# Will this change to a Trainium2 kernel pass its check?

The kernel runs 3 model parts in a row (unet, mamba780, pythia1b) on the 8 cores of one Trainium2 chip. It is written with Tile and Bass and kept as a source tree under src/, which a build step joins into one file. The check builds it, runs it in the instruction-level simulator with the race detector on, and compares the outputs with a reference. The source before the change passes.

## The change

~~~diff
--- a/src/mamba/prep.py
+++ b/src/mamba/prep.py
@@ -1,7 +1,8 @@
 from concourse import mybir
-from src.common.norm import rsqrt
+from src.common.norm import rsqrt_act
+from src.common.tables import LOGS, preload
 from src.common.warm import busy
-from src.mamba.config import CH, EPS, OWN, POS
+from src.mamba.config import CH, OWN, POS
 from src.mamba.plan import G_A
 ALU = mybir.AluOpType
 ACT = mybir.ActivationFunctionType
@@ -11,6 +12,7 @@
     nc, a = k.nc, k.arena
     T, A, V = nc.tensor, nc.scalar, nc.vector
     y0, h, ss, rs, junk, col, res, ident = [a[f"y0.{i}"] for i in range(3)], *(a["ma." + n] for n in ("h", "ss", "rs", "junk", "col", "res")), a["ident"]
+    preload(k, LOGS)
     def squares(i):
         s.act.chain(A)
         s.act.up(A.activation(out=junk[:, 0:CUT], in_=y0[i][:, 0:CUT], func=ACT.Square, accum_out=ss[:, i, 0:1]))
@@ -50,26 +52,27 @@
     s.act.hold(V, squared)
     s.dve.chain(V)
     s.dve.up(V.tensor_reduce(out=rs[:, :], in_=ss[:, :, :], axis=mybir.AxisListType.X, op=ALU.add))
-    s.dve.hold(nc.gpsimd)
-    rsqrt(k, s, rs[:, :], rs[:, :], EPS, 1.0 / CH)
-    s.pool.owns(rs)
+    s.dve.hold(A)
+    rsqrt_act(k, s, rs[:, :], rs[:, :], 1.0 / CH)
+    s.act.owns(rs)
     keep(2)
     keep(3)
-    s.pe.hold(V, kept)
-    tail = a.half(RES)[:, 0:320].rearrange("p (c t) -> p c t", t=32)
-    s.dve.up(V.tensor_copy(out=res[:, 0:10, :], in_=tail[:, :, 8:32]))
-    s.dve.up(V.tensor_copy(out=res[:, 10:12, :], in_=tail[:, 0:2, 8:32]))
+    def residual():
+        s.pe.hold(V, kept)
+        tail = a.half(RES)[:, 0:320].rearrange("p (c t) -> p c t", t=32)
+        s.dve.up(V.tensor_copy(out=res[:, 0:10, :], in_=tail[:, :, 8:32]))
+        s.dve.up(V.tensor_copy(out=res[:, 10:12, :], in_=tail[:, 0:2, 8:32]))
     s.dve.owns(res, junk, ss)
     for c in (s.pe, s.act, s.dve):
         c.owns(*y0)
     s.pe.owns(ident)
     s.act.owns(col, junk, ss)
     s.dve.owns(col)
-    return [ready[c] for c in range(OWN)]
+    return [ready[c] for c in range(OWN)], residual
 def scale(k, s):
     nc, a = k.nc, k.arena
     V, T, dg, rs = nc.vector, nc.tensor, a["ma.dg"], a["ma.rs"]
-    s.pool.hold(V)
+    s.act.hold(V)
     for i in range(3):
         n = s.dve.up(V.tensor_scalar(out=dg[:, i, :], in0=a["eye"][:, :], scalar1=rs[:, i : i + 1], scalar2=None, op0=ALU.mult))
     s.dve.hold(T, n)
--- a/src/mamba/project.py
+++ b/src/mamba/project.py
@@ -70,7 +70,7 @@
             for head in (2 * m, 2 * m + 1):
                 decay.spread(k, s, head, ready, spent)
         gated, faded, zs, turned = {}, {}, [], {}
-        tiles = prep.run(k, s)
+        tiles, residual = prep.run(k, s)
         preload(k, SOFTPLUS)
         matmuls(wu, 128 * PUT, tiles)
         projected = decay.project(k, s)
@@ -81,6 +81,7 @@
         matmuls(wu, 128 * GET)
         keep()
         scale(x[:, 0, :])
+        residual()
         ready = split()
         convolve(PUT, True)
         scale(x[:, 1, :])
~~~

## Review

The change moves the rs square root from the pool queue to the scalar engine and delays two residual copies. What does prep.py order around rs, res and the y0 tiles?

~~~text
$ cat -n src/mamba/prep.py | sed -n '1,80p'
1	from concourse import mybir
2	from src.common.norm import rsqrt
3	from src.common.warm import busy
4	from src.mamba.config import CH, EPS, OWN, POS
5	from src.mamba.plan import G_A
6	ALU = mybir.AluOpType
7	ACT = mybir.ActivationFunctionType
8	RES, SCALE = 5, 6
9	CUT = 768
10	def run(k, s):
11	    nc, a = k.nc, k.arena
12	    T, A, V = nc.tensor, nc.scalar, nc.vector
13	    y0, h, ss, rs, junk, col, res, ident = [a[f"y0.{i}"] for i in range(3)], *(a["ma." + n] for n in ("h", "ss", "rs", "junk", "col", "res")), a["ident"]
14	    def squares(i):
15	        s.act.chain(A)
16	        s.act.up(A.activation(out=junk[:, 0:CUT], in_=y0[i][:, 0:CUT], func=ACT.Square, accum_out=ss[:, i, 0:1]))
17	        s.act.chain(A)
18	        s.act.up(A.activation(out=junk[:, 0:256], in_=y0[i][:, 0:256], func=ACT.Square, accum_out=ss[:, i, 1:2]))
19	        x = y0[i][:, CUT:1280]
20	        s.dve.chain(V)
21	        s.dve.up(V.scalar_tensor_tensor(out=junk[:, CUT:1280], in0=x, scalar=1.0, in1=x, op0=ALU.mult, op1=ALU.mult, accum_out=ss[:, i, 2:3]))
22	    for i in range(3):
23	        for c in range(10):
24	            at = 384 * (c % 2) + 128 * i
25	            ins = T.transpose(out=a.half(c // 2)[:, at : at + 128], in_=y0[i][:, 128 * c : 128 * c + 128], identity=ident[:, :])
26	        turned = s.pe.up(ins)
27	        if i < 2:
28	            busy(k, s, 3)
29	            squares(i)
30	    for c in range(10):
31	        ins = T.transpose(out=a.half(RES)[:, 32 * c : 32 * c + 32], in_=y0[2][96:128, 128 * c : 128 * c + 128], identity=ident[96:128, 96:128])
32	    kept, ready = s.pe.up(ins), {}
33	    busy(k, s, 2)
34	    squares(2)
35	    s.pe.hold(A, turned)
36	    s.pe.hold(V, turned)
37	    def keep(b):
38	        if b == 0:
39	            ready[0] = ready[1] = s.dve, s.dve.up(V.tensor_copy(out=h[:, 0:2, :], in_=a.half(0)[:, 0 : 2 * POS].rearrange("p (c t) -> p c t", t=POS)))
40	        for c in (2 * b, 2 * b + 1) if b else ():
41	            src, gain = a.half(b)[:, 384 * (c % 2) : 384 * (c % 2) + POS], col[:, G_A + c : G_A + c + 1]
42	            if b < 4:
43	                ready[c] = s.dve, s.dve.up(V.tensor_scalar(out=h[:, c, :], in0=src, scalar1=gain, scalar2=None, op0=ALU.mult))
44	            else:
45	                ready[c] = s.act, s.act.up(A.activation(out=h[:, c, :], in_=src, func=ACT.Copy, scale=gain))
46	    squared = s.act.n
47	    keep(4)
48	    keep(0)
49	    keep(1)
50	    s.act.hold(V, squared)
51	    s.dve.chain(V)
52	    s.dve.up(V.tensor_reduce(out=rs[:, :], in_=ss[:, :, :], axis=mybir.AxisListType.X, op=ALU.add))
53	    s.dve.hold(nc.gpsimd)
54	    rsqrt(k, s, rs[:, :], rs[:, :], EPS, 1.0 / CH)
55	    s.pool.owns(rs)
56	    keep(2)
57	    keep(3)
58	    s.pe.hold(V, kept)
59	    tail = a.half(RES)[:, 0:320].rearrange("p (c t) -> p c t", t=32)
60	    s.dve.up(V.tensor_copy(out=res[:, 0:10, :], in_=tail[:, :, 8:32]))
61	    s.dve.up(V.tensor_copy(out=res[:, 10:12, :], in_=tail[:, 0:2, 8:32]))
62	    s.dve.owns(res, junk, ss)
63	    for c in (s.pe, s.act, s.dve):
64	        c.owns(*y0)
65	    s.pe.owns(ident)
66	    s.act.owns(col, junk, ss)
67	    s.dve.owns(col)
68	    return [ready[c] for c in range(OWN)]
69	def scale(k, s):
70	    nc, a = k.nc, k.arena
71	    V, T, dg, rs = nc.vector, nc.tensor, a["ma.dg"], a["ma.rs"]
72	    s.pool.hold(V)
73	    for i in range(3):
74	        n = s.dve.up(V.tensor_scalar(out=dg[:, i, :], in0=a["eye"][:, :], scalar1=rs[:, i : i + 1], scalar2=None, op0=ALU.mult))
75	    s.dve.hold(T, n)
76	    for i in range(3):
77	        ins = T.matmul(a.bank[SCALE][:, 128 * i : 128 * i + 128], lhsT=a["ones32"][:, :], rhs=dg[:, i, :], start=True, stop=True)
78	    n = s.pe.up(ins)
79	    def evacuate():
80	        s.pe.hold(V, n)
~~~

The diff shows project.py calling prep.run and later residual() after scale of x block 0. What does project.py run between these two points, and on which engines?

~~~text
$ cat -n src/mamba/project.py | sed -n '1,80p'
1	from concourse import mybir
2	from src.common.pe import group
3	from src.common.tables import EXP, SILU, SOFTPLUS, preload
4	from src.mamba import decay, mix, plan, prep
5	from src.mamba.config import GET, OWN, POS, PUT, TAPS, VAL
6	ALU = mybir.AluOpType
7	ACT = mybir.ActivationFunctionType
8	PROJ, FIRST = (0, 1), 7
9	SLOT = {PUT: 1, GET: 2, 0: 0}
10	def run(k):
11	    nc, a = k.nc, k.arena
12	    T, A, V, col = nc.tensor, nc.scalar, nc.vector, a["ma.col"]
13	    h, wu, wz, R, x, acc, uc, sg, link, fade, diag, up = (a["ma." + n] for n in ("h", "wu", "wz", "R", "x", "acc", "uc", "sg", "link", "fade", "diag", "up"))
14	    with k.sections.open("ma.project") as s:
15	        banks, freed, mixed, soft, spent = [], [], {}, {}, []
16	        def matmuls(w, at, tiles=None):
17	            n = len(banks)
18	            bank = a.bank[PROJ[n % 2] if n else FIRST]
19	            if n >= 2:
20	                s.dve.hold(T, freed[n - 2])
21	            for c in range(OWN):
22	                if tiles:
23	                    line, count = tiles[c]
24	                    line.hold(T, count)
25	                ins = T.matmul(bank[:, 0:POS], lhsT=w[:, c, at : at + 128], rhs=h[:, c, :], start=c == 0, stop=c == OWN - 1)
26	            banks.append((bank[:, 0:POS], s.pe.up(ins)))
27	        def scale(out):
28	            bank, n = banks[len(freed)]
29	            s.pe.hold(V, n)
30	            freed.append(s.dve.up(V.tensor_tensor(out=out, in0=bank, in1=R[:, :], op=ALU.mult)))
31	        def convolve(m, scaled=False):
32	            u, out, tap = x[:, len(mixed) % 2, :], acc[:, SLOT[m], :], lambda j: col[:, plan.tap(m, j) : plan.tap(m, j) + 1]
33	            if not scaled:
34	                s.dve.hold(V, list(mixed.values())[-2])
35	                scale(u)
36	            s.dve.hold(V, freed[len(mixed)])
37	            s.dve.up(V.tensor_scalar(out=out, in0=u, scalar1=tap(3), scalar2=None, op0=ALU.mult))
38	            for back in (1, 2, 3):
39	                s.dve.chain(V)
40	                mixed[m] = s.dve.up(V.scalar_tensor_tensor(out=out[:, back:], in0=u[:, 0 : POS - back], scalar=tap(3 - back), in1=out[:, back:], op0=ALU.mult, op1=ALU.add))
41	        def convolve_pe(m, bank):
42	            s.dve.hold(T, freed[2 + m])
43	            at = TAPS * (m - 1)
44	            turned[m] = bank[:, 0:POS], s.pe.up(group(T, bank[:, 0:POS], ((diag[:, at + j, :], up[:, m - 1, j : j + POS]) for j in range(TAPS))))
45	        def soften(m):
46	            if m in turned:
47	                src, n = turned[m]
48	                s.pe.hold(A, n)
49	            else:
50	                src = acc[:, SLOT[m], :]
51	                s.dve.hold(A, mixed[m])
52	            soft[m] = s.act.up(A.activation(out=uc[:, m, :], in_=src, func=ACT.Silu))
53	        def gates(m):
54	            s.dve.hold(A, zs[m])
55	            gated[m] = s.act.up(A.activation(out=sg[:, m, :], in_=sg[:, m, :], func=ACT.Silu))
56	        def links():
57	            s.act.hold(T, soft[GET])
58	            b0, b1 = a.bank[4], a.bank[5]
59	            s.act.hold(T, spent[-1])
60	            for i, out in enumerate((b0[:, 0:POS], b1[:, 0:256], b1[:, 256:384])):
61	                ins = T.matmul(out, lhsT=uc[:, PUT, 128 * i : 128 * i + 128], rhs=uc[:, GET, 128 * i : POS], start=True, stop=True)
62	            s.pe.hold(A, s.pe.up(ins))
63	            s.act.up(A.copy(out=link[:, 0:384], in_=b0[:, 0:384]))
64	            s.act.up(A.copy(out=link[:, 384:768], in_=b1[:, 0:384]))
65	            return s.act.n
66	        def fades(m):
67	            for head in (2 * m, 2 * m + 1):
68	                faded[head] = s.dve.up(V.tensor_tensor(out=fade[:, head, :], in0=fade[:, head, :], in1=link[:, :], op=ALU.mult))
69	        def spread(m):
70	            for head in (2 * m, 2 * m + 1):
71	                decay.spread(k, s, head, ready, spent)
72	        gated, faded, zs, turned = {}, {}, [], {}
73	        tiles = prep.run(k, s)
74	        preload(k, SOFTPLUS)
75	        matmuls(wu, 128 * PUT, tiles)
76	        projected = decay.project(k, s)
77	        keep = prep.scale(k, s)
78	        ready = decay.steps(k, s, projected)
79	        preload(k, EXP)
80	        split = decay.turn(k, s, decay.sums(k, s, ready))
~~~

The diff places residual() near line 83 of project.py. What follows that point in the same function, and does anything there read res or reuse the half named RES?

~~~text
$ cat -n src/mamba/project.py | sed -n '81,140p'
81	        matmuls(wu, 128 * GET)
82	        keep()
83	        scale(x[:, 0, :])
84	        ready = split()
85	        convolve(PUT, True)
86	        scale(x[:, 1, :])
87	        matmuls(wu, 0)
88	        spread(0)
89	        convolve(GET, True)
90	        matmuls(wu, 128)
91	        spread(1)
92	        convolve(0)
93	        matmuls(wu, 256)
94	        s.pe.done(wu)
95	        spread(2)
96	        scale(up[:, 0, 3 : 3 + POS])
97	        scale(up[:, 1, 3 : 3 + POS])
98	        preload(k, SILU)
99	        soften(PUT)
100	        soften(GET)
101	        matmuls(wz, 0)
102	        matmuls(wz, 128)
103	        linked = links()
104	        convolve_pe(1, a.bank[3])
105	        soften(0)
106	        soften(1)
107	        s.act.hold(T, linked)
108	        convolve_pe(2, a.bank[5])
109	        scale(sg[:, 0, :])
110	        zs.append(freed[-1])
111	        s.act.hold(V, linked)
112	        mix.turn(k, s, 0, soft, faded, fades)
113	        soften(2)
114	        scale(sg[:, 1, :])
115	        zs.append(freed[-1])
116	        mix.turn(k, s, 1, soft, faded, fades)
117	        matmuls(wz, 256)
118	        s.pe.done(wz, h)
119	        mix.heads(k, s, 0, faded)
120	        mix.turn(k, s, 2, soft, faded, fades)
121	        mix.heads(k, s, 1, faded)
122	        scale(sg[:, 2, :])
123	        zs.append(freed[-1])
124	        for m in range(VAL):
125	            gates(m)
126	        mix.heads(k, s, 2, faded)
127	        for m in range(VAL):
128	            mix.gate(k, s, m, gated)
129	        s.dve.owns(up)
130	        s.pe.owns(diag, up, a["ma.wdt"], a["ones"], a["ones32"], a["upto"], a["eye"], a["sel"], a["mask"], a["ident"])
131	        s.act.owns(col)
132	        s.dve.owns(a["ma.na"], a["ma.per"], a["ma.rs"], a["ma.skip"], a["eye"], R, x, link, col)
133	        s.act.owns(link)
134	        s.all_own(acc, uc, sg, fade, *(a["ma." + n] for n in ("dt", "dta", "d3", "dg", "nrun", "R3", "run", "lo", "vd", "y", "y2", "yg")), *a.bank)
~~~

The diff imports rsqrt_act in place of rsqrt from src/common/norm.py. What do both functions compute, on which engine, and how is EPS applied in each?

~~~text
$ cat -n src/common/norm.py | sed -n '1,70p'
1	from concourse import mybir
2	ALU = mybir.AluOpType
3	ACT = mybir.ActivationFunctionType
4	def rsqrt(k, s, out, src, eps, scale=None):
5	    P = k.nc.gpsimd
6	    n, w = out.shape[0], out.free_size()
7	    first, op = (0.0, ALU.max) if scale is None else (scale, ALU.mult)
8	    s.pool.up(P.tensor_scalar(out=out, in0=src, scalar1=first, scalar2=eps, op0=op, op1=ALU.add))
9	    s.pool.chain(P)
10	    power = k.arena["power"]
11	    s.pool.owns(power)
12	    return s.pool.up(P.tensor_tensor(out=out, in0=out, in1=power[0:n, 0:w], op=ALU.pow))
13	def rsqrt_act(k, s, out, src, scale):
14	    A, eps = k.nc.scalar, k.arena["eps5"]
15	    s.act.up(A.activation(out=out, in_=src, func=ACT.Ln, bias=eps[0 : out.shape[0], :], scale=scale))
16	    s.act.chain(A)
17	    s.act.owns(eps)
18	    return s.act.up(A.activation(out=out, in_=out, func=ACT.Exp, scale=-0.5))
~~~

These lines show the rsqrt pair moving from gpsimd to the scalar engine with tile eps5. Five hazards open: the RES half against later bank writers, kept copies held late, act waits in scale, tables after LOGS, and the life of eps5 and res. The residual copies now come after decay.project, decay.steps and decay.sums. Which banks do those functions in decay.py write, and on which counts do they wait?

~~~text
$ cat -n src/mamba/decay.py | sed -n '1,80p'
1	from concourse import mybir
2	from src.common.pe import group
3	from src.common.pe import turn as turn_tiles
4	from src.mamba.config import OWN, POS, SEG
5	ALU = mybir.AluOpType
6	ACT = mybir.ActivationFunctionType
7	DT, COL, ROW = 2, 3, 2
8	PAIRS = ((4, 5), (6, 7))
9	def project(k, s):
10	    a, T = k.arena, k.nc.tensor
11	    for i in range(3):
12	        ins = group(T, a.bank[DT][:, 6 * i : 6 * i + 6], ((a["ma.h"][:, c, 128 * i : 128 * i + 128], a["ma.wdt"][:, c, :]) for c in range(OWN)))
13	    return s.pe.up(ins)
14	def steps(k, s, projected):
15	    nc, a = k.nc, k.arena
16	    V, dt, dta = nc.vector, a["ma.dt"], a["ma.dta"]
17	    bank, flat = a.bank[DT], dt[:, :, :].rearrange("p i h -> p (i h)")
18	    s.pe.hold(V, projected)
19	    for i in range(3):
20	        s.dve.up(V.scalar_tensor_tensor(out=dt[:, i, :], in0=bank[:, 6 * i : 6 * i + 6], scalar=a["ma.rs"][:, i : i + 1], in1=a["ma.per"][:, 12:18], op0=ALU.mult, op1=ALU.add))
21	    s.dve.hold(nc.scalar)
22	    s.act.hold(V, s.act.up(nc.scalar.activation(out=flat, in_=flat, func=ACT.Softplus)))
23	    rate, d3 = a["ma.na"][:, :].unsqueeze(1).to_broadcast([128, 3, 6]), a["ma.d3"]
24	    s.dve.up(V.tensor_tensor(out=dta[:, :, :], in0=dt[:, :, :], in1=rate, op=ALU.mult))
25	    s.dve.chain(V)
26	    for term in range(3):
27	        ready = s.dve.up(V.tensor_copy(out=d3[:, :, 6 * term : 6 * term + 6], in_=dta[:, :, :]))
28	        s.dve.chain(V)
29	        if term < 2:
30	            s.dve.up(V.tensor_tensor(out=dta[:, :, :], in0=dta[:, :, :], in1=d3[:, :, 6 * term : 6 * term + 6], op=ALU.subtract))
31	            s.dve.chain(V)
32	    return ready
33	def sums(k, s, ready):
34	    nc, a = k.nc, k.arena
35	    T, V, d3, upto, nrun, col = nc.tensor, nc.vector, a["ma.d3"], a["upto"], a["ma.nrun"], a.bank[COL]
36	    s.dve.hold(T, ready)
37	    for i in range(3):
38	        terms = ((upto if r == i else a["ones"], d3[:, r, 6 * term : 6 * term + 6]) for r in range(i + 1) for term in range(3))
39	        ins = group(T, col[:, 6 * i : 6 * i + 6], ((lhs[:, :], rhs) for lhs, rhs in terms))
40	    s.pe.hold(V, s.pe.up(ins))
41	    return s.dve.up(V.tensor_scalar_mul(nrun[:, :, :].rearrange("p i h -> p (i h)"), col[:, 0:18], -1.0))
42	def turn(k, s, ready):
43	    nc, a = k.nc, k.arena
44	    T, V, R3, row = nc.tensor, nc.vector, a["ma.R3"], a.bank[ROW]
45	    s.dve.hold(T, ready)
46	    n = s.pe.up(turn_tiles(T, row, (a["ma.nrun"][:, i, :] for i in range(3)), a["eye"][:, :]))
47	    rest, lo, minus = a["ma.run"], a["ma.lo"], row[0:6, 0:POS]
48	    def split():
49	        s.pe.hold(V, n)
50	        s.dve.up(V.tensor_scalar_mul(R3[0:6, :], minus, -1.0))
51	        s.dve.chain(V)
52	        s.dve.up(V.scalar_tensor_tensor(out=rest[:, :], in0=minus, scalar=-1.0, in1=R3[0:6, :], op0=ALU.mult, op1=ALU.subtract))
53	        s.dve.chain(V)
54	        s.dve.up(V.tensor_copy(out=lo[:, :], in_=rest[:, :]))
55	        s.dve.chain(V)
56	        s.dve.up(V.tensor_copy(out=R3[32:38, :], in_=lo[:, :]))
57	        return s.dve.up(V.tensor_tensor(out=R3[64:70, :], in0=rest[:, :], in1=lo[:, :], op=ALU.subtract))
58	    return split
59	def spread(k, s, h, ready, spent):
60	    nc, a = k.nc, k.arena
61	    T, A, R3, sel = nc.tensor, nc.scalar, a["ma.R3"], a["sel"]
62	    s.dve.hold(T, ready)
63	    if h >= 2:
64	        s.act.hold(T, spent[h - 2])
65	    banks = [a.bank[b] for b in PAIRS[h % 2]]
66	    marks = []
67	    for i in range(3):
68	        n, out = POS - 128 * i, banks[0][:, 0:POS] if i == 0 else banks[1][:, 256 * (i - 1) : 256 * (i - 1) + POS - 128 * i]
69	        T.matmul(out, lhsT=sel[:, h, :], rhs=R3[:, 128 * i : POS], start=True, stop=False)
70	        ins = T.matmul(out[:, 0:128], lhsT=a["ident"][:, :], rhs=a["mask"][:, :], start=False, stop=True)
71	        if i != 1:
72	            marks.append(s.pe.up(ins))
73	    for i in range(3):
74	        s.pe.hold(A, marks[min(i, 1)])
75	        src = banks[0][:, 0:POS] if i == 0 else banks[1][:, 256 * (i - 1) : 256 * (i - 1) + POS - 128 * i]
76	        n = s.act.up(A.activation(out=a["ma.fade"][:, h, SEG[i] : SEG[i + 1]], in_=src, func=ACT.Exp, bias=a["ma.nrun"][:, i, h : h + 1], scale=1.0))
77	    spent.append(n)
~~~

The RES half is number 5 and its bank is not yet known. Where are half, eps5, power and the section counters defined or used across src?

~~~text
$ grep -rnE 'def half|eps5|\"power\"|def hold|def chain|def owns|def up\(|def done|def all_own|LOGS|rsqrt' src
src/mamba/tail.py:3:from src.common.norm import rsqrt_act
src/mamba/tail.py:5:from src.common.tables import LOGS, preload
src/mamba/tail.py:35:        preload(k, LOGS)
src/mamba/tail.py:40:        rsqrt_act(k, s, tot[:, :], tot[:, :], 1.0 / INNER)
src/mamba/prep.py:2:from src.common.norm import rsqrt
src/mamba/prep.py:54:    rsqrt(k, s, rs[:, :], rs[:, :], EPS, 1.0 / CH)
src/pythia/norm.py:2:from src.common.norm import rsqrt_act
src/pythia/norm.py:4:from src.common.tables import LOGS, preload
src/pythia/norm.py:17:        preload(k, LOGS)
src/pythia/norm.py:28:        rsqrt_act(k, s, var[:, :], bank[:, B : 2 * B], 1.0 / CH)
src/pythia/attend.py:4:from src.common.tables import GELU, LOGS, preload
src/pythia/attend.py:15:        preload(k, LOGS)
src/pythia/load.py:22:def up(k, ins):
src/common/norm.py:4:def rsqrt(k, s, out, src, eps, scale=None):
src/common/norm.py:10:    power = k.arena["power"]
src/common/norm.py:13:def rsqrt_act(k, s, out, src, scale):
src/common/norm.py:14:    A, eps = k.nc.scalar, k.arena["eps5"]
src/common/arena.py:42:    def half(self, i):
src/common/tables.py:1:SILU, EXP, LOGS = "silu_and_others", "exp_and_others", "natural_log_exp_and_others"
src/common/order.py:9:    def up(self, ins, by=1):
src/common/order.py:13:    def hold(self, engine, n=None):
src/common/order.py:17:    def owns(self, *tensors):
src/common/order.py:19:    def done(self, *tensors):
src/common/order.py:21:    def chain(self, engine):
src/common/order.py:29:    def all_own(self, *tensors):
src/common/consts.py:10:    ("power", [128, 8], F32),
src/common/consts.py:11:    ("eps5", [128, 1], F32),
src/common/consts.py:31:        up(pool.memset(a["power"][:, :], -0.5))
src/common/consts.py:32:        up(pool.memset(a["eps5"][:, :], 1e-5))
src/common/consts.py:40:        s.pool.owns(ident, ones, gmix, a["power"], a["eps5"], a["blank"])
src/unet/norm.py:3:from src.common.tables import LOGS, preload
src/unet/norm.py:113:        preload(k, LOGS)
src/unet/conv.py:1:from src.common.tables import LOGS, SILU, preload
src/unet/conv.py:11:        preload(k, LOGS)
~~~

The tile named ma.res is filled later under the change. Which lines of src name ma.res or ma.rs or the y0 tiles?

~~~text
$ grep -rnE 'ma\.res|\"res\"|\"rs\"|y0|ma\.rs|\"junk\"|ma\.junk|\"ss\"' src
src/mamba/tail.py:32:    T, V, pays, tot, xp, res = nc.tensor, nc.vector, a["ma.pays"], a["ma.tot"], a["xp"], a["ma.res"]
src/mamba/decay.py:20:        s.dve.up(V.scalar_tensor_tensor(out=dt[:, i, :], in0=bank[:, 6 * i : 6 * i + 6], scalar=a["ma.rs"][:, i : i + 1], in1=a["ma.per"][:, 12:18], op0=ALU.mult, op1=ALU.add))
src/mamba/project.py:132:        s.dve.owns(a["ma.na"], a["ma.per"], a["ma.rs"], a["ma.skip"], a["eye"], R, x, link, col)
src/mamba/rows.py:38:        y0 = a[f"y0.{i}"]
src/mamba/rows.py:40:            out=a[f"ma.y1s{i}"][:, :], in0=total[:, GROUP * i : GROUP * i + GROUP], scalar=tot[:, 24 + i : 25 + i], in1=y0[:, bass.ds(pid * GROUP, GROUP)], op0=ALU.mult, op1=ALU.add))
src/mamba/rows.py:42:        s.dve.owns(y0)
src/mamba/plan.py:15:    at = a.pack("u", 32768, ("ma.junk", [128, 1280], BF16), ("ma.dg", [128, 3, 128], F32), ("ma.R", [128, POS], F32), ("ma.x", [128, 2, POS], F32))
src/mamba/plan.py:22:        ("ma.ss", [128, 3, 3], F32), ("ma.rs", [128, 3], F32), ("ma.dt", [128, 3, 6], F32), ("ma.dta", [128, 3, 6], F32), ("ma.d3", [128, 3, 18], BF16), ("ma.nrun", [128, 3, 6], F32),
src/mamba/plan.py:23:        ("ma.res", [128, 12, 24], BF16), ("ma.mid", [128, 12, 24], F32), ("ma.tot", [128, 27], F32), ("xp", [128, 16, 24], BF16),
src/mamba/prep.py:13:    y0, h, ss, rs, junk, col, res, ident = [a[f"y0.{i}"] for i in range(3)], *(a["ma." + n] for n in ("h", "ss", "rs", "junk", "col", "res")), a["ident"]
src/mamba/prep.py:16:        s.act.up(A.activation(out=junk[:, 0:CUT], in_=y0[i][:, 0:CUT], func=ACT.Square, accum_out=ss[:, i, 0:1]))
src/mamba/prep.py:18:        s.act.up(A.activation(out=junk[:, 0:256], in_=y0[i][:, 0:256], func=ACT.Square, accum_out=ss[:, i, 1:2]))
src/mamba/prep.py:19:        x = y0[i][:, CUT:1280]
src/mamba/prep.py:25:            ins = T.transpose(out=a.half(c // 2)[:, at : at + 128], in_=y0[i][:, 128 * c : 128 * c + 128], identity=ident[:, :])
src/mamba/prep.py:31:        ins = T.transpose(out=a.half(RES)[:, 32 * c : 32 * c + 32], in_=y0[2][96:128, 128 * c : 128 * c + 128], identity=ident[96:128, 96:128])
src/mamba/prep.py:64:        c.owns(*y0)
src/mamba/prep.py:71:    V, T, dg, rs = nc.vector, nc.tensor, a["ma.dg"], a["ma.rs"]
src/mamba/prep.py:87:            y0 = k.arena[f"y0.{i}"]
src/mamba/prep.py:88:            s.pool.up(k.nc.gpsimd.tensor_copy(out=y0[:, 1280:1536], in_=y0[:, 0:256]))
src/mamba/prep.py:89:            s.pool.owns(y0)
src/schedule.py:64:    behind(a["un.y0s2"])
src/unet/layer.py:32:    gather(k.tc, *([(a[f"y0.{i}"][:, 0:1280], a[f"un.y0s{i}"][:, :], "R p c -> S p (R c)", None)] for i in range(3)))
src/unet/layer.py:34:    rows = k.arena["y0.3"]
src/unet/layer.py:35:    return rows[:, 0:1280], k.arena["un.y0s3"][:, :], lambda r: rows[:, MINE * r : MINE * r + MINE]
src/unet/layer.py:39:            k.nc.sync.dma_start(out=outs[0][128 * i : 128 * i + 128, :], in_=k.arena[f"y0.{i}"][:, 0:1280])
src/unet/layer.py:43:        k.nc.sync.dma_start(out=rows[:, 0:MINE], in_=k.arena["un.y0s3"][:, :])
src/unet/layer.py:44:        k.nc.sync.dma_start(out=rows[:, MINE:1280], in_=k.arena["y0.3"][:, MINE:1280])
src/unet/plan.py:29:        ("un.mixalla", [128, 8, 256], BF16), ("un.mixallb", [128, 8, 128], BF16), ("un.mixallc", [128, 8, 128], BF16), *((f"un.y0s{i}", [128, 160], BF16) for i in range(3)),
src/unet/plan.py:42:    a.pack("keep", 0, *((f"y0.{i}", [128, 1536], BF16) for i in range(3)), ("y0.3", [128, CH], BF16), ("un.y0s3", [128, 160], BF16))
src/unet/out.py:13:            s.dve.up(nc.vector.tensor_copy(out=a[f"un.y0s{i}"][:, :], in_=bank[i][:, 0:160]))
src/unet/out.py:14:            s.dve.done(a[f"un.y0s{i}"])
~~~

The greps place ma.res in src/mamba/plan.py and its other user in tail.py; decay.py uses banks 2 to 7. What exactly do up, hold, owns, done and chain record in order.py, since owns(res) now stands ahead of the delayed copies?

~~~text
$ cat -n src/common/order.py | sed -n '1,75p'
1	from contextlib import contextmanager
2	SETS = 6
3	LINES = ("pe", "act", "dve", "pool", "aux")
4	def views(tensors):
5	    return [t[:] for t in {t.name: t for t in tensors}.values()]
6	class Count:
7	    def __init__(self, tc, name):
8	        self.sem, self.n, self.tensors, self.early = tc.alloc_semaphore(name), 0, [], {}
9	    def up(self, ins, by=1):
10	        ins.then_inc(self.sem, by)
11	        self.n += by
12	        return self.n
13	    def hold(self, engine, n=None):
14	        n = self.n if n is None else n
15	        if n > 0:
16	            engine.wait_ge(self.sem, n)
17	    def owns(self, *tensors):
18	        self.tensors += tensors
19	    def done(self, *tensors):
20	        self.early.setdefault(self.n, []).extend(tensors)
21	    def chain(self, engine):
22	        self.hold(engine)
23	class Section:
24	    def __init__(self, counts):
25	        for c in counts:
26	            c.n, c.tensors, c.early = 0, [], {}
27	        self.pe, self.act, self.dve, self.pool, self.aux = counts
28	        self.rows, self.values, self.sums = [], [], []
29	    def all_own(self, *tensors):
30	        for c in (self.pe, self.act, self.dve, self.pool, self.aux):
31	            if c.n:
32	                c.owns(*tensors)
33	class Sections:
34	    def __init__(self, tc):
35	        self.tc, self.turn = tc, 0
36	        self.sets = [[Count(tc, f"{line}{i}") for line in LINES] for i in range(SETS)]
37	    @contextmanager
38	    def open(self, name):
39	        counts = self.sets[self.turn % SETS]
40	        self.turn += 1
41	        done, s, nc = {}, Section(counts), self.tc.nc
42	        with self.tc.tile_critical(name=name, done=done):
43	            yield s
44	            for c, engine in zip(counts, (nc.tensor, nc.scalar, nc.vector, nc.gpsimd)):
45	                if c.n in c.early and c.tensors:
46	                    c.hold(engine)
47	                    c.up(engine.nop())
48	            for c in counts:
49	                for n, tensors in sorted({**c.early, **({c.n: c.early.get(c.n, []) + c.tensors} if c.n else {})}.items()):
50	                    done[(c.sem, n)] = views(tensors)
~~~

Ownership is collected at the end of a section, so owns(res) standing ahead of the copies does no harm. The half function stands at line 42 of arena.py. Which bank is half 5, and how are tiles packed?

~~~text
$ cat -n src/common/arena.py | sed -n '1,80p'
1	from concourse import mybir
2	BF16 = mybir.dt.bfloat16
3	F32 = mybir.dt.float32
4	SIZE = {BF16: 2, F32: 4}
5	ZONES = {}
6	_cursor = 0
7	for _name, _bytes in (
8	    ("const", 6656),
9	    ("vec", 4608),
10	    ("keep", 12544),
11	    ("w1", 33792),
12	    ("w2", 9376),
13	    ("w3", 32768),
14	    ("kv", 24576),
15	    ("u", 88448),
16	):
17	    ZONES[_name] = (_cursor, _bytes)
18	    _cursor += _bytes
19	TOTAL = _cursor
20	BANKS = 8
21	def bytes_of(shape, dtype):
22	    n = SIZE[dtype]
23	    for d in shape[1:]:
24	        n *= d
25	    return (n + 31) // 32 * 32
26	class Arena:
27	    def __init__(self, nc):
28	        self.nc, self.t = nc, {}
29	        nc.alloc_sbuf_tensor("arena", [128, TOTAL], mybir.dt.uint8)
30	        self.base = nc.sbuf_base - TOTAL
31	        self.bank = [nc.alloc_psum_tensor(f"bank{i}", [128, 512], F32) for i in range(BANKS)]
32	    def pack(self, zone, start, *rows):
33	        first, room = ZONES[zone]
34	        for name, shape, dtype in rows:
35	            assert name not in self.t, name
36	            self.t[name] = self.nc.alloc_sbuf_tensor_at(name.replace(".", "_"), list(shape), dtype, offset=self.base + first + start)
37	            start += bytes_of(shape, dtype)
38	            assert start <= room, f"{name} ends at {start} of {room} bytes in zone {zone}"
39	        return start
40	    def __getitem__(self, name):
41	        return self.t[name]
42	    def half(self, i):
43	        return self.bank[i][:, :].bitcast(BF16)
~~~

Half i is bank i, so RES is bank 5, and spread waits on the split count, after residual(). ma.junk, ma.dg and ma.R stand in one pack call and ma.res in another. Which offsets and neighbours do ma.res, ma.rs and ma.junk have in plan.py?

~~~text
$ cat -n src/mamba/plan.py | sed -n '1,50p'
1	from src.common.arena import BF16, F32
2	from src.mamba.config import IN, MINE, POS, VAL
3	ROWS = 35
4	G_A, G_O, TAP = 0, 12, 15
5	def tap(m, j):
6	    return TAP + 3 * j + m if m < VAL else TAP + 12 + 2 * j + m - VAL
7	def weights(a):
8	    a.pack("w1", 0, ("ma.wu", [128, IN, MINE + 256], BF16), ("ma.wz", [128, IN, MINE], BF16), ("ma.h", [128, IN, POS], BF16))
9	    a.pack("w2", 0, ("ma.wdt", [128, IN, 6], BF16), ("ma.wo", [128, VAL, 1536], BF16))
10	    a.pack(
11	        "vec", 2560,
12	        ("ma.rows", [ROWS, 128], BF16), ("ma.col", [128, ROWS], F32), ("ma.head", [1, 18], BF16), ("ma.per", [128, 18], F32), ("ma.skip", [128, 3], F32), ("ma.na", [128, 6], F32),
13	    )
14	def place(a):
15	    at = a.pack("u", 32768, ("ma.junk", [128, 1280], BF16), ("ma.dg", [128, 3, 128], F32), ("ma.R", [128, POS], F32), ("ma.x", [128, 2, POS], F32))
16	    at = a.pack("u", at, ("ma.acc", [128, VAL, POS], F32), ("ma.diag", [128, 8, 128], BF16), ("ma.up", [128, 2, POS + 4], BF16))
17	    at = a.pack("u", at, ("ma.uc", [128, VAL + 2, POS], BF16), ("ma.sg", [128, VAL, POS], BF16), ("ma.vd", [128, 3, MINE], BF16), ("ma.link", [128, 768], BF16))
18	    at = a.pack("u", at, ("ma.fade", [128, 6, 768], BF16), ("ma.y", [128, VAL, POS], BF16), ("ma.y2", [128, VAL, POS], BF16), ("ma.yg", [128, VAL, POS], BF16))
19	    a.pack(
20	        "u", at,
21	        ("ma.R3", [96, POS], BF16), ("ma.run", [6, POS], F32), ("ma.lo", [6, POS], BF16), ("ma.dtb", [128, 6], F32),
22	        ("ma.ss", [128, 3, 3], F32), ("ma.rs", [128, 3], F32), ("ma.dt", [128, 3, 6], F32), ("ma.dta", [128, 3, 6], F32), ("ma.d3", [128, 3, 18], BF16), ("ma.nrun", [128, 3, 6], F32),
23	        ("ma.res", [128, 12, 24], BF16), ("ma.mid", [128, 12, 24], F32), ("ma.tot", [128, 27], F32), ("xp", [128, 16, 24], BF16),
24	        ("ma.pay", [128, 342], BF16), ("ma.pays", [128, 8, 342], BF16),
25	    )
26	    a.pack("u", 32768, ("ma.part", [128, 8, 3, 192], BF16), *((f"ma.y1s{i}", [128, 192], BF16) for i in range(3)))
27	    a.pack("u", 32768, ("ma.half", [128, 4, 576], BF16), ("ma.total", [128, 576], F32))
28	    a.pack("w2", 0, ("ma.parts", [128, 8, 576], BF16))
29	    a.pack("u", 32768 + 2560 + 1536 + 1536 + 3072 + 4608 + 2048 + 1568, *((f"ma.y1.{i}", [128, 1536], BF16) for i in range(3)))
~~~

The grep shows tail.py line 32 binding ma.res and line 35 preloading LOGS. Which engine reads res there, and what orders that read after the vector copies?

~~~text
$ cat -n src/mamba/tail.py | sed -n '1,80p'
1	from concourse import mybir
2	from src.common.arena import F32
3	from src.common.norm import rsqrt_act
4	from src.common.pe import group
5	from src.common.tables import LOGS, preload
6	from src.mamba.config import INNER, POS, TAIL, VAL
7	ALU = mybir.AluOpType
8	PART, SUM = 3, 4
9	N = 12 * TAIL
10	SQ = TAIL + 3
11	def squares(pay):
12	    return pay.bitcast(F32)[..., N // 2 : N // 2 + SQ]
13	def partial(k):
14	    nc, a = k.nc, k.arena
15	    T, V, y2, yg, wo, ones, pay = nc.tensor, nc.vector, a["ma.y2"], a["ma.yg"], a["ma.wo"], a["ones"], a["ma.pay"]
16	    bank, last = a.bank[PART], slice(POS - TAIL, POS)
17	    with k.sections.open("ma.partial") as s:
18	        tiles = range(VAL)
19	        group(T, bank[:, N : N + TAIL], ((ones[:, :], y2[:, m, last]) for m in tiles))
20	        for i in range(3):
21	            group(T, bank[:, N + TAIL + i : N + TAIL + i + 1], ((y2[:, m, 128 * i : 128 * i + 128], ones[:, 0:1]) for m in tiles))
22	        for n in range(12):
23	            ins = group(T, bank[:, TAIL * n : TAIL * n + TAIL], ((wo[:, m, 128 * n : 128 * n + 128], yg[:, m, last]) for m in tiles))
24	        s.pe.hold(V, s.pe.up(ins))
25	        s.dve.up(V.tensor_copy(out=pay[:, 0:N], in_=bank[:, 0:N]))
26	        s.dve.up(V.tensor_copy(out=squares(pay[:, :]), in_=bank[:, N : N + SQ]))
27	        s.dve.done(pay)
28	        s.pe.owns(y2, yg, wo, ones)
29	        s.all_own(bank)
30	def finish(k, fill):
31	    nc, a = k.nc, k.arena
32	    T, V, pays, tot, xp, res = nc.tensor, nc.vector, a["ma.pays"], a["ma.tot"], a["xp"], a["ma.res"]
33	    bank = a.bank[SUM]
34	    with k.sections.open("ma.finish") as s:
35	        preload(k, LOGS)
36	        fill(s)
37	        s.pe.up(group(T, bank[:, 0:N], ((a["ident"][:, :], pays[:, r, 0:N]) for r in range(8))))
38	        s.dve.up(V.tensor_reduce(out=tot[:, :], in_=squares(pays[:, :, :]).rearrange("p r c -> p c r"), axis=mybir.AxisListType.X, op=ALU.add))
39	        s.dve.hold(nc.scalar)
40	        rsqrt_act(k, s, tot[:, :], tot[:, :], 1.0 / INNER)
41	        s.act.hold(V)
42	        s.pe.hold(V)
43	        sums = bank[:, 0:N].rearrange("p (n t) -> p n t", t=TAIL)
44	        scale = tot[:, 0:TAIL].unsqueeze(1).to_broadcast([128, 12, TAIL])
45	        mid = a["ma.mid"]
46	        s.dve.up(V.tensor_tensor(out=mid[:, :, :], in0=sums, in1=scale, op=ALU.mult))
47	        s.dve.chain(V)
48	        s.dve.up(V.tensor_tensor(out=xp[:, 0:12, :], in0=mid[:, :, :], in1=res[:, :, :], op=ALU.add))
49	        s.dve.chain(V)
50	        s.dve.up(V.tensor_copy(out=xp[:, 12:16, :], in_=xp[:, 0:4, :]))
51	        s.dve.done(xp)
52	        s.pe.owns(a["ident"])
53	        s.dve.owns(mid, res)
54	        s.all_own(pays, tot, bank)
~~~

The eps of the old code was the constant EPS in src/mamba/config.py, the new tile is filled with 1e-5. What value does EPS have?

~~~text
$ grep -rnE 'EPS|^CH|OWN|POS *=|PUT, *GET|PUT *=|import.*config' src
src/mamba/config.py:4:OWN = 10
src/mamba/config.py:8:PUT, GET = VAL, VAL + 1
src/mamba/config.py:10:EPS = 1e-5
src/mamba/decay.py:4:from src.mamba.config import OWN, POS, SEG
src/mamba/decay.py:12:        ins = group(T, a.bank[DT][:, 6 * i : 6 * i + 6], ((a["ma.h"][:, c, 128 * i : 128 * i + 128], a["ma.wdt"][:, c, :]) for c in range(OWN)))
src/mamba/project.py:5:from src.mamba.config import GET, OWN, POS, PUT, TAPS, VAL
src/mamba/project.py:21:            for c in range(OWN):
src/mamba/project.py:25:                ins = T.matmul(bank[:, 0:POS], lhsT=w[:, c, at : at + 128], rhs=h[:, c, :], start=c == 0, stop=c == OWN - 1)
src/mamba/setup.py:3:from src.mamba.config import OWN, TAPS, VAL
src/mamba/setup.py:39:                s.dve.up(V.scalar_tensor_tensor(out=w[:, t, :], in0=w[:, OWN + t, :], scalar=gain(OWN + t), in1=w[:, t, :], op0=ALU.mult, op1=ALU.add))
src/mamba/prep.py:4:from src.mamba.config import CH, EPS, OWN, POS
src/mamba/prep.py:54:    rsqrt(k, s, rs[:, :], rs[:, :], EPS, 1.0 / CH)
src/mamba/prep.py:68:    return [ready[c] for c in range(OWN)]
src/pythia/config.py:6:EPS = 1e-5
src/pythia/config.py:8:DOWN = (0, 3, 6, 8)
src/pythia/mlp.py:3:from src.pythia.config import B, DOWN, IN, PART, UP
src/pythia/mlp.py:37:                    piece = max(i for i in range(3) if DOWN[i] <= t)
src/pythia/mlp.py:38:                    w = wd[piece][:, t - DOWN[piece], cols(n)]
src/pythia/plan.py:2:from src.pythia.config import B, DOWN, HEAD, IN, PART, PAST, UP
src/pythia/plan.py:17:    a.pack("w1", 0, *((f"py.wdown{i}", [128, DOWN[i + 1] - DOWN[i], 2048], BF16) for i in range(3)))
src/pythia/load.py:1:from src.pythia.config import B, DOWN
src/pythia/load.py:27:    k.stream.load("py.wdown", [(w, w[:, :, :], rows[:, DOWN[part] : DOWN[part + 1], :])])
src/unet/norm.py:5:from src.unet.config import EPS, HALF, PAD, ROW, TILES
src/unet/norm.py:55:        dve.up(V.tensor_scalar(out=var[:, :], in0=var[:, :], scalar1=0.0, scalar2=EPS, op0=ALU.max, op1=ALU.add))
src/unet/config.py:8:EPS = 1e-6
src/unet/layer.py:4:CHANNELS = "R (p a) c -> S (R p) a c"
~~~

The table members were not shown. Does the check confirm that the moved copies and the scalar square root leave each access ordered?

## Verdict

1. The change computes rs on the scalar engine (Ln, Exp) instead of gpsimd and issues the two res copies after keep() and scale(x[:, 0, :]).
2. rs: prep.py 52 writes it on vector; s.dve.hold(A) precedes Ln, norm.py 16 chains before Exp, and s.act.hold(V) in scale precedes the dg reads and decay.py 20. Pool did this before. No cycle: Exp needs the vector reduce, whose own waits (prep.py 50-51) are for the act Squares and for earlier vector work, the copies of keep(0) and keep(1) included.
3. Counts: ready[8] and ready[9] are taken in keep(4), before the new increments; later act counts are values returned by up.
4. Bank 5, the largest risk: the PE work between prep.run and residual() writes banks 7, 2, 6, 3, 2 and 1 (project.py 18, decay.py 7, prep.py 8). spread(0) writes bank 5 after s.dve.hold(T, ready) with the split() count, which follows both copies on vector. s.pe.hold(V, kept) still guards their read.
5. res: order.py 47-50 lists owned tiles at the final count, so the early owns(res) covers the late copies before tail.py 48. ma.res has its own bytes in plan.py.
6. eps5 is written in consts.py 32 and owned there and in norm.py 17. EPS is 1e-5 in both versions.
7. Tables: Exp in the LOGS set was not read, but tail.py 35-40 uses the pair; likely harmless, as is the rounding difference, left open.

Forecast: passes.

## The check

~~~text
tile_stack_unet_mamba780_pythia1b.py: 45 modules, 1952 lines
Relative error of output 0 in the simulator: 3.822e-03
Relative error of output 1 in the simulator: 5.809e-03
Relative error of output 2 in the simulator: 6.598e-03
1 passed
~~~

## What the pass rests on

The check passed, with relative errors of at most 6.598e-03. The weightiest guard was the vector count from split(), taken after the residual copies and held by the tensor engine before spread(0) writes bank 5. Does the check fail when the copies come after that count?

The count returned by split() follows both residual copies on the vector engine, so s.dve.hold(T, ready) in decay.spread keeps the tensor engine from writing bank 5 before the copies have read it. With residual() issued after spread(0), that count is reached before the copies, and s.pe.hold(V, kept) in prep.py only asks for the old transposes. Nothing then orders the reads of bank 5 with the matmuls of head 0.

~~~diff
--- a/src/mamba/project.py
+++ b/src/mamba/project.py
@@ -81,12 +81,12 @@
         matmuls(wu, 128 * GET)
         keep()
         scale(x[:, 0, :])
-        residual()
         ready = split()
         convolve(PUT, True)
         scale(x[:, 1, :])
         matmuls(wu, 0)
         spread(0)
+        residual()
         convolve(GET, True)
         matmuls(wu, 128)
         spread(1)
~~~

Data race: the simulator likely stops with a RaceCondition on bank 5 between a matmul of decay.spread and a residual tensor_copy in prep.py; the build itself should succeed.

~~~text
tile_stack_unet_mamba780_pythia1b.py: 45 modules, 1952 lines
E   concourse.bass_interp.WorkerRaceCondition: Worker process crashed during simulation: 1 (exit code 1), 2 (exit code 1), 3 (exit code 1), 4 (exit code 1), 5 (exit code 1), 6 (exit code 1), 7 (exit code 1), 8 (exit code 1)
E   Worker 1 raised bass_rust.PsumBankConflict: PSUM bank conflict (core 0): DVE READ(bank5) and the earlier PE WRITE(bank5) both use PSUM bank 5, partitions 0-31, and nothing orders them: the earlier instruction is PE instruction #841 and engine DVE is only synchronized with PE instructions through #825. Two engines may not access one 2048-byte PSUM bank within the same 32-partition quadrant at the same time, reads included and whether or not their bytes overlap (here partitions 0-127 on PE and 0-127 on DVE): the bank is one single-ported RAM per partition and the hardware does not arbitrate. On trn2 the NEFF runs to completion and NRT reports TRAINIUM_NC_ERROR_TYPE_PSUM_COLLISION (NRT_EXEC_COMPLETED_WITH_ERR, code 1004), a colliding read can return corrupted data and a colliding Activation or DVE write is mostly dropped; measured for every pairing of a PE write, an Activation read or write and a DVE read or write in one block, clean across quadrants and across banks. Order the two with a semaphore wait, or put them on different banks. (neuron-cc's scheduler fences such pairs, in a 
E   Prior Instruction I-2199 :  PE Matmult out=[dt.float32@bank5_set+256:[[512, 128], [1, 128]]] in=[dt.bfloat16@timed_kernel/mask_111_set:[[128, 128], [1, 128]], dt.bfloat16@timed_kernel/ident_102_set:[[128, 128], [1, 128]]] start_tensor_calc=False stop_tensor_calc=True tile_size=(128, 128) tile_position=(0, 0)  update:S[pe0]++1 layer=timed_kernel
E   Current Instruction I-2220 : DVE TensorCopy wait:S[pe0]>=10 out=[dt.bfloat16@timed_kernel/ma_res_240_set:[[288, 128], [1, 240]]] in=[dt.bfloat16@bank5_set+8:[[1024, 128], [32, 10], [1, 24]]]  update:S[dve0]++1 layer=timed_kernel
E   Prior WRITE AP: PhysicalAccessPattern(ap=[[512, 128], [1, 128]], offset=256, dtype=dt.float32, dynamic_ap_info=None, memref='bank5', memsetref='bank5_set', shape_register=None, bass_ap=None)
E   Current READ AP: PhysicalAccessPattern(ap=[[1024, 128], [32, 10], [1, 24]], offset=8, dtype=dt.bfloat16, dynamic_ap_info=None, memref='bank5', memsetref='bank5_set', shape_register=None, bass_ap=None)
E   Prior Instruction Traceback:
E     File "test_sim_stack_unet_mamba780_pythia1b.py", line 1161, in test_tile_stack_unet_mamba780_pythia1b
E       _rtest()
E     File "test_sim_stack_unet_mamba780_pythia1b.py", line 867, in test_tile_stack_unet_mamba780_pythia1b
E       _ret = tile_stack_unet_mamba780_pythia1b_kernel(tc, ins, outs)
E     File "src/main.py:16, in tile_stack_unet_mamba780_pythia1b_kernel
E       schedule__run(tc, ins, outs)
E     File "src/schedule.py:69, in schedule__run
E       mamba_layer__body(k)
E     File "src/mamba/layer.py:9, in mamba_layer__body
E       mamba_project__run(k)
E     File "src/mamba/project.py:88, in mamba_project__run
E       spread(0)
E     File "src/mamba/project.py:71, in spread
E       mamba_decay__spread(k, s, head, ready, spent)
E     File "src/mamba/decay.py:70, in mamba_decay__spread
E       ins = T.matmul(out[:, 0:128], lhsT=a["ident"][:, :], rhs=a["mask"][:, :], start=False, stop=True)
E   Current Instruction Traceback:
E     File "test_sim_stack_unet_mamba780_pythia1b.py", line 1161, in test_tile_stack_unet_mamba780_pythia1b
E       _rtest()
E     File "test_sim_stack_unet_mamba780_pythia1b.py", line 867, in test_tile_stack_unet_mamba780_pythia1b
E       _ret = tile_stack_unet_mamba780_pythia1b_kernel(tc, ins, outs)
E     File "src/main.py:16, in tile_stack_unet_mamba780_pythia1b_kernel
E       schedule__run(tc, ins, outs)
E     File "src/schedule.py:69, in schedule__run
E       mamba_layer__body(k)
E     File "src/mamba/layer.py:9, in mamba_layer__body
E       mamba_project__run(k)
E     File "src/mamba/project.py:89, in mamba_project__run
E       residual()
E     File "src/mamba/prep.py:63, in residual
E       s.dve.up(V.tensor_copy(out=res[:, 0:10, :], in_=tail[:, :, 8:32]))
E   (The other workers' errors are in this exception's `raised`, and on stderr.)
1 failed
~~~

## Why

In src/mamba/project.py the changed kernel calls residual() before split(), so the two vector copies that read bank 5 into ma.res stand ahead of the count that split() returns, and decay.spread holds the tensor engine on that count before its matmuls write bank 5. With residual() moved behind spread(0), worker 1 raised PsumBankConflict: the DVE TensorCopy carried a wait for pe0 at 10, and nothing ordered it with the earlier PE Matmult. The runs do not isolate the waits around ma.rs or the preload of LOGS. The forecast for that try named RaceCondition; worker 1's error was PsumBankConflict. In these runs the residual copies out of bank 5 held when issued before the split() count that spread(0) waits for, and failed when issued after spread(0).

Read before the verdict: src/mamba/prep.py:1-80, src/mamba/project.py:1-80, src/mamba/project.py:81-140, src/common/norm.py:1-70, src/mamba/decay.py:1-80, src/common/order.py:1-75, src/common/arena.py:1-80, src/mamba/plan.py:1-50, src/mamba/tail.py:1-80.
